# Will this change to a Trainium2 kernel pass its check?

The kernel runs 3 model parts in a row (switch, bloom560, glmedge) on the 8 cores of one Trainium2 chip. It is written with Tile and Bass and kept as a source tree under src/, which a build step joins into one file. The check builds it, runs it in the instruction-level simulator with the race detector on, and compares the outputs with a reference. The source before the change passes.

## The change

~~~diff
--- a/src/bloom560/outproj.py
+++ b/src/bloom560/outproj.py
@@ -17,8 +17,7 @@
     for lo, hi in HALVES:
         for r in range(8):
             last = nc.tensor.matmul(a.ps[:, lo:hi], a.got2[:, r, :], a.wo2[:, r, lo:hi], start=False, stop=r == 7, skip_group_check=True)
-            if r == 7 or not ticks:
-                ticks.append(k.pe(last))
+        ticks.append(k.pe(last))
     return ticks
 def norm(k, ticks):
     nc, a, pe, v, s, dve, act = k.nc, k.a, k.pe, k.nc.vector, k.nc.scalar, k.dve, k.act
--- a/src/bloom560/sections.py
+++ b/src/bloom560/sections.py
@@ -2,7 +2,8 @@
 from src.common.kernel import ACTF
 from src.common.norm import LN_EXP
 from src.common.order import finished, section
-from src.common.warm import after, touch, warm
+from src.common.stream import rest
+from src.common.warm import touch, warm
 from src.glmedge import front as glm_front
 from src.glmedge import load as glm_load
 from src.glmedge import mlp as glm_mlp
@@ -25,18 +26,18 @@
         pe="ps ident vrows wraw2 ba2 wext2 bx2 wqkv2 zall2_0 zall2_1 vt2 qa2 qb2 k2 p2 pt2 v2 nat2 zeros",
         act="ps zeros bias2 qa2 vt2 v2 s2 negm2 p2 pt2",
         dve="ps cols bias2 qb2 k2 alibi2 negm2 s2 pt2 rec2 nat2 mix2",
-        pool="strip3 zall2_1 seen",
+        pool="strip3",
     ):
         glm_front.constants(k)
         touch(k, pe="wqkv2", act="qa2 vt2 v2 p2", dve="k2 qb2 s2 mix2")
         biases = prepare.biases(k)
         warm(k, 3, 9)
-        after(k, k.nc.sync, "zall2_1")
-        load.load_up(k, (3, 4, 5, 6))
+        rest(k, "z2t")
+        load.load_up(k, (6,))
         k.dve.wait(k.nc.sync, biases)
         load.load_up(k, (2, 7))
         load.load_row_biases(k)
-        load.load_down(k, range(3))
+        load.load_down(k, range(5))
         attention.attention(k, biases)
 def feed(k):
     nc = k.nc
@@ -48,13 +49,12 @@
     ):
         gain = glm_load.load_gain(k)
         touch(k, pe="wo2 wu2_0 wu2_3 wu2_6 wu2_2 wu2_7 wd2_0 wd2_1", act="hid2", dve="z3 h3t")
+        rest(k, "mix2")
+        late = load.load_down(k, range(5, 8))
+        loaded = glm_load.load_gate_up(k) | {"g": gain}
         outproj.begin(k)
         warm(k, 2, 7)
-        arrived, *ticks = outproj.project(k)
-        k.pe.wait(nc.sync, arrived)
-        late = load.load_down(k, range(3, 8))
-        k.pe.wait(nc.sync, ticks[1])
-        loaded = glm_load.load_gate_up(k) | {"g": gain}
+        ticks = outproj.project(k)
         ready = outproj.norm(k, ticks)
         glm_front.own_rows(k)
         finished(k, k.dve, "own3")
--- a/src/common/constants.py
+++ b/src/common/constants.py
@@ -14,7 +14,6 @@
     ("ones", [128], BF),
     ("zeros", [512], BF),
     ("same16", [16], BF),
-    ("seen", [2], BF),
     ("side", [4], F32),
     ("sides", [2], F32),
 )
--- a/src/common/exchange.py
+++ b/src/common/exchange.py
@@ -26,22 +26,21 @@
             cc.wait_entry_barrier(synchronizes=[])
             masks = [get_cc_xor_peer_info(arm.logical ^ r, r, node_id_4=arm.node_id_4).peer_dma_mask for r in range(1, 8)]
             cc.wait_inc(cc.sems[0], sum(mask.bit_count() for mask in masks), acquire=[every])
-def rows_to_rank0(k, tile, every, out):
-    sync, n = k.nc.sync, tile.shape[1]
-    through_hbm = every is None
-    every = k.nc.dram_tensor(f"{tile.display_name}_all", [8, 128, n], BF) if through_hbm else every
-    rows = out[:, :].rearrange("(b r j) f -> b j r f", b=4, r=8)
-    own = lambda: sync.dma_start(out=rows[:, :, 0, :], in_=tile[:])
-    if through_hbm:
-        own()
-    def store(blocks):
-        if 0 in blocks and not through_hbm:
-            own()
+class Rows:
+    def __init__(self, k, tile, every, out):
+        self.k, self.tile, self.through_hbm = k, tile, every is None
+        self.every = k.nc.dram_tensor(f"{tile.name}_all", [8, 128, tile.shape[1]], BF) if self.through_hbm else every
+        self.rows = out[:, :].rearrange("(b r j) f -> b j r f", b=4, r=8)
+    def own(self):
+        self.k.nc.sync.dma_start(out=self.rows[:, :, 0, :], in_=self.tile[:])
+    def send(self):
+        every, hbm = self.every, self.through_hbm
+        to_rank0(self.k, self.tile[:], every[:, :, :], (lambda rank: every[rank, :, :]) if hbm else (lambda rank: every[:, rank, :]))
+    def store(self, blocks):
         for b in blocks:
-            part = every[1:, 32 * b : 32 * b + 32, :].rearrange("r j f -> j r f") if through_hbm else every[32 * b : 32 * b + 32, 1:, :]
-            sync.dma_start(out=rows[b, :, 1:, :], in_=part)
-    to_rank0(k, tile[:], every[:, :, :], (lambda rank: every[rank, :, :]) if through_hbm else (lambda rank: every[:, rank, :]))
-    return store
+            rows = slice(32 * b, 32 * b + 32)
+            part = self.every[1:, rows, :].rearrange("r j f -> j r f") if self.through_hbm else self.every[rows, 1:, :]
+            self.k.nc.sync.dma_start(out=self.rows[b, :, 1:, :], in_=part)
 def blocks_to_rank0(k, tile, every, out):
     k.nc.sync.dma_start(out=out[0:16, :], in_=tile[0:16, :])
     to_rank0(k, tile[0:16, :], every[:, :], lambda rank: every[16 * rank : 16 * rank + 16, :])
--- a/src/common/stream.py
+++ b/src/common/stream.py
@@ -19,4 +19,6 @@
 def landed(engine, *tickets):
     for sem, count in tickets:
         engine.wait_ge(sem, count)
+def rest(k, name):
+    k.stream.load(getattr(k.a, name), k.a.first_column(name)[0:1, :], k.ins["bloom560_b_o"][0:1].unsqueeze(0))
 
--- a/src/common/warm.py
+++ b/src/common/warm.py
@@ -12,7 +12,4 @@
             last = eng.activation(column(name), k.a.zeros[:, 0:1], ACTF.Copy) if eng is nc.scalar else eng.memset(column(name), 0.0)
         if names:
             c.wait(eng, c(last))
-def after(k, engine, name):
-    g = k.nc.gpsimd
-    k.pool.wait(engine, k.pool(g.tensor_copy(k.a.seen[0:1, 0:1], k.a.first_column(name)[0:1, :])))
 
--- a/src/glmedge/sections.py
+++ b/src/glmedge/sections.py
@@ -9,7 +9,7 @@
         dve="ps gate3 hid3 part3",
     ):
         k.nc.scalar.preload_act_table_set("silu_and_others")
-        touch(k, pe="w3g wd3 own3 y1b", act="x4 gate3 part3")
+        touch(k, pe="w3g own3 y1b", act="x4 gate3 part3")
         mlp.residual(k)
         warm(k, 3, 11)
         turned = mlp.turn(k)
--- a/src/schedule.py
+++ b/src/schedule.py
@@ -1,11 +1,12 @@
 from src.bloom560 import sections as bloom
-from src.common.exchange import blocks_to_rank0, exchange, on_rank0, rows_to_rank0
+from src.common.exchange import Rows, blocks_to_rank0, exchange, on_rank0
 from src.glmedge import sections as glm
 from src.switch import sections as switch
 from src.switch.fallback import fallback, read_flag
 HEADS, ROWS = "R p S t -> S p R t", "R (S j) a f -> S (R j) a f"
 def run(k):
     a = k.a
+    y0, y1 = Rows(k, a.y0b, None, k.outs[0]), Rows(k, a.y1b, a.y1all, k.outs[1])
     with k.tc.manual_schedule():
         switch.attend(k)
         exchange(k, [(a.got1[:], a.mix1[:])], rearrange=HEADS)
@@ -19,15 +20,16 @@
         halves = enumerate((a.zall2_0, a.zall2_1))
         exchange(k, [(out[:].rearrange("p r k t -> p r (k t)"), a.z2t[:, c, :, :].rearrange("p k t -> p (k t)")) for c, out in halves], repeat="R p f -> S p R f")
         bloom.attend(k)
+        y0.own()
         exchange(k, [(a.got2[:], a.mix2[:])], rearrange=HEADS)
-        store_y0 = rows_to_rank0(k, a.y0b, None, k.outs[0])
+        y0.send()
         bloom.feed(k)
         exchange(k, [(a.x4n[:], a.z4[1:32:2, :])], repeat="R j f -> S (R j) f")
-        store_y1 = rows_to_rank0(k, a.y1b, a.y1all, k.outs[1])
+        y1.send()
         glm.feed(k)
-        on_rank0(k, lambda: (store_y0(range(4)), store_y1(range(2))))
+        on_rank0(k, lambda: (y0.store(range(4)), y1.own(), y1.store(range(2))))
         exchange(k, [(a.parts3[:], a.part3[:])], rearrange="R (S j) f -> S (R j) f", sizes=dict(j=16))
         glm.finish(k)
-        on_rank0(k, lambda: store_y1(range(2, 4)))
+        on_rank0(k, lambda: y1.store(range(2, 4)))
         blocks_to_rank0(k, a.y2b, a.y2all, k.outs[2])
 
--- a/src/switch/sections.py
+++ b/src/switch/sections.py
@@ -3,7 +3,7 @@
 from src.common import columns, constants
 from src.common.norm import LN_EXP
 from src.common.order import finished, section
-from src.common.stream import landed
+from src.common.stream import landed, rest
 from src.common.warm import touch, warm
 from src.switch import attention, experts, front, load, outproj, qkv, route
 def attend(k):
@@ -99,6 +99,8 @@
         constants.build_rows(k)
         k.dve(k.nc.vector.tensor_copy(a.gm1f[:], a.gm1[:]))
         outproj.begin(k)
+        rest(k, "mix1")
+        bloom_load.load_up(k, (0, 1))
         touch(k, pe="wo1", act="sent", dve="h1", bank=6)
         ticks = outproj.project(k)
         outproj.select(k, ticks)
@@ -117,13 +119,12 @@
         touch(k, pe="compact", act="hc relu1", dve="hid1")
         warm(k, 5, 2)
         tail = k.pool(nc.gpsimd.memset(a.hid1[:, :, experts.SLOTS :], 0.0))
-        arrived = k.pe.n + 1
+        rest(k, "sent")
+        got_down = load.load_expert(k, "down")
+        bloom_load.load_out_projection(k)
+        bloom_load.load_up(k, (3, 4, 5))
         ready = experts.compaction(k)
         warm(k, 5, 3)
-        k.pe.wait(nc.sync, arrived)
-        got_down = load.load_expert(k, "down")
-        bloom_load.load_out_projection(k)
-        bloom_load.load_up(k, (0, 1))
         aside = prepare.alongside(k)
         hid = experts.gate_up(k, ready, aside)
         for _ in aside:
~~~

## Review

Nothing has been printed yet besides the change itself, which moves weight loads earlier, adds rest() and removes pool-based after(). Which source files exist, so that the memory layout, the stream class and the section order can be found?

~~~text
$ wc -l src/*
    1 src/NAME
   45 src/bloom560/attention.py
    4 src/bloom560/config.py
   24 src/bloom560/front.py
   36 src/bloom560/load.py
   35 src/bloom560/mlp.py
   52 src/bloom560/outproj.py
   23 src/bloom560/plan.py
   59 src/bloom560/prepare.py
   34 src/bloom560/qkv.py
   71 src/bloom560/sections.py
  206 src/build.py
   40 src/common/arena.py
   16 src/common/columns.py
   55 src/common/constants.py
   48 src/common/exchange.py
   26 src/common/kernel.py
   16 src/common/norm.py
   32 src/common/order.py
   92 src/common/softmax.py
   21 src/common/stream.py
   17 src/common/warm.py
    3 src/glmedge/config.py
   32 src/glmedge/front.py
   13 src/glmedge/load.py
   71 src/glmedge/mlp.py
   16 src/glmedge/plan.py
   23 src/glmedge/sections.py
   29 src/main.py
   32 src/schedule.py
   51 src/switch/attention.py
   12 src/switch/combine.py
    6 src/switch/config.py
   71 src/switch/experts.py
   48 src/switch/fallback.py
   54 src/switch/front.py
   22 src/switch/load.py
   52 src/switch/outproj.py
   44 src/switch/plan.py
   51 src/switch/qkv.py
   70 src/switch/route.py
  131 src/switch/sections.py
 1784 total
~~~

The listing showed forty-two files, among them src/common/arena.py, src/common/stream.py and the three plan.py files. How does src/common/stream.py issue a load, and which semaphore or wait does it attach to each one?

~~~text
$ cat -n src/common/stream.py | sed -n '1,21p'
1	RING = 16
2	class Stream:
3	    def __init__(self, tc):
4	        self.queue = tc.nc.sync
5	        self.ring = [tc.alloc_semaphore(f"load{i}") for i in range(RING)]
6	        self.next, self.counts, self.done = 0, [0] * RING, {}
7	    def reset(self):
8	        self.counts, self.done = [0] * RING, {}
9	    def load(self, tensor, out, in_):
10	        i = self.next
11	        self.next = (i + 1) % RING
12	        sem = self.ring[i]
13	        if self.counts[i]:
14	            self.queue.wait_ge(sem, self.counts[i])
15	        self.queue.dma_start(out=out, in_=in_).then_inc(sem, 16)
16	        self.counts[i] += 16
17	        self.done.setdefault((sem, self.counts[i]), []).append(tensor[:])
18	        return sem, self.counts[i]
19	def landed(engine, *tickets):
20	    for sem, count in tickets:
21	        engine.wait_ge(sem, count)
~~~

The listing showed src/common/arena.py with 40 lines, which by its name likely places the tiles in memory. How are the tile offsets given, and what does first_column return?

~~~text
$ cat -n src/common/arena.py | sed -n '1,40p'
1	from concourse import mybir
2	BF, F32, I32 = mybir.dt.bfloat16, mybir.dt.float32, mybir.dt.int32
3	SIZE = {BF: 2, F32: 4, I32: 4}
4	BYTES = 210_944
5	W0 = 0
6	WD2, WU2, WO2, WQ2 = 0, 65_536, 131_072, 147_456
7	A0 = 158_208
8	C0 = 206_848
9	def nbytes(free, dtype):
10	    n = SIZE[dtype]
11	    for x in free:
12	        n *= x
13	    return n
14	class Arena:
15	    def __init__(self, tc, *plans):
16	        nc = tc.nc
17	        nc.alloc_sbuf_tensor("arena", [128, BYTES], mybir.dt.uint8)
18	        base = nc.sbuf_base - BYTES
19	        self.plan = {}
20	        for plan in plans:
21	            for name, (offset, free, dtype) in plan.items():
22	                assert name not in self.plan and offset % 32 == 0 and offset + nbytes(free, dtype) <= BYTES, name
23	                self.plan[name] = (offset, free, dtype)
24	                setattr(self, name, nc.alloc_sbuf_tensor_at(name, [128, *free], dtype, offset=base + offset))
25	        self.ps = nc.alloc_psum_tensor("ps", [128, 4096], F32)
26	    def first_column(self, name):
27	        column = getattr(self, name)[:]
28	        while len(column.shape) > 2:
29	            column = column[:, 0]
30	        return column[:, 0:1]
31	    def bank(self, b, n=1, dtype=F32):
32	        view = self.ps[:, 512 * b : 512 * (b + n)]
33	        return view if dtype == F32 else view.bitcast(dtype)
34	def stack(base, *items, end=BYTES):
35	    plan, at = {}, base
36	    for name, free, dtype in items:
37	        plan[name] = (at, free, dtype)
38	        at += -(-nbytes(free, dtype) // 32) * 32
39	    assert at <= end, (items[-1][0], at, end)
40	    return plan
~~~

The listing showed src/bloom560/plan.py with 23 lines. At which offsets do the bloom560 weights wu2, wd2 and wo2 and the tiles z2t and mix2 lie, if this file gives them?

~~~text
$ cat -n src/bloom560/plan.py | sed -n '1,23p'
1	from src.common.arena import A0, BF, F32, W0, WD2, WO2, WQ2, WU2, stack
2	PLAN = {
3	    **{f"wd2_{c}": (WD2 + 8192 * c, [4, 1024], BF) for c in range(8)},
4	    **{f"wu2_{c}": (WU2 + 8192 * c, [4096], BF) for c in range(8)},
5	    **stack(WO2, ("wo2", [8, 1024], BF)),
6	    **stack(WQ2, ("wraw2", [3, 6, 128], BF), ("wqkv2", [6, 3, 128], BF), end=A0),
7	    **stack(WU2 + 16_384, ("wext2", [3, 6, 128], BF), end=WU2 + 21_504),
8	    **stack(W0 + 40_960, ("s2", [2, 1024], F32), ("p2", [2, 1024], BF), ("pt2", [2, 1024], BF), end=W0 + 57_344),
9	    **stack(W0 + 57_344, ("alibi2", [2, 1024], F32), end=WU2),
10	    **stack(
11	        A0,
12	        ("y0b", [768], BF), ("z2", [768], BF), ("z2t", [2, 6, 64], BF), ("qa2", [1024], BF), ("qb2", [1024], BF), ("k2", [1024], BF),
13	        ("vt2", [1024], BF), ("v2", [8, 2, 65], BF), ("nat2", [4, 64], BF), end=A0 + 22_016,
14	    ),
15	    **stack(A0 + 22_016, ("zall2_0", [8, 6, 64], BF), ("zall2_1", [8, 6, 64], BF), ("mix2", [8, 128], BF), ("got2", [8, 128], BF)),
16	    **stack(A0 + 22_016, ("hid2", [32, 128], BF), ("h3t", [8, 128], BF), ("z3", [1024], BF)),
17	    **stack(A0 + 38_944, ("y1b", [1024], BF), ("brow2", [2, 1024], BF), end=A0 + 45_088),
18	    **stack(
19	        A0 + 47_136,
20	        ("slope2", [2], BF), ("ga2", [6], BF), ("ba2", [6], BF), ("gx2", [6], BF), ("bx2", [6], BF), ("ga2f", [6], F32), ("gx2f", [6], F32),
21	        ("gm2", [8], BF), ("bm2", [8], BF), ("gm2f", [8], F32), ("bm2f", [8], F32), ("negm2", [16], F32), ("rec2", [8], F32), ("bias2", [4], F32), ("st2", [4, 6], F32), ("mv2", [2], F32), ("shift2", [1], F32), end=A0 + 48_160,
22	    ),
23	}
~~~

The listing showed src/glmedge/plan.py with 16 lines. At which offsets do the glmedge weights lie that the change now loads before the bloom560 output projection?

~~~text
$ cat -n src/glmedge/plan.py | sed -n '1,16p'
1	from src.common.arena import A0, BF, F32, WO2, WU2, stack
2	PLAN = {
3	    **stack(WO2, ("w3g", [2, 8, 768], BF), ("w3u", [2, 8, 768], BF), end=A0 + 22_016),
4	    **stack(WU2, ("wd3", [6, 2048], BF)),
5	    **stack(A0 + 22_016, ("part3", [2048], BF), ("parts3", [2048], BF)),
6	    **stack(A0 + 22_016, ("z4", [1024], BF)),
7	    **stack(WU2 + 24_576, ("y2all", [2048], BF), ("y1all", [8, 1024], BF), ("y2b", [2048], BF)),
8	    **stack(A0 + 30_208, ("hid3", [6, 128], BF), ("gate3", [768], F32), ("x4", [8, 128], BF), ("junk3", [512], BF), end=A0 + 38_400),
9	    **stack(A0 + 45_088, ("x4n", [1024], BF)),
10	    **stack(
11	        A0 + 38_400,
12	        ("own3", [128], BF), ("r3", [2], F32), ("g3", [2, 8], BF), ("g3f", [2, 8], F32),
13	        end=A0 + 38_944,
14	    ),
15	    **stack(A0 + 48_160, ("strip3", [240], BF)),
16	}
~~~

The listing showed src/common/order.py with 32 lines, which by its name likely holds section and finished. How does a section order its tiles against the ones before it?

~~~text
$ cat -n src/common/order.py | sed -n '1,32p'
1	from contextlib import contextmanager
2	class Counter:
3	    def __init__(self, tc, name, engine):
4	        self.sem, self.engine, self.n = tc.alloc_semaphore(name), engine, 0
5	        self.seen = {}
6	    def __call__(self, ins, by=1):
7	        ins.then_inc(self.sem, by)
8	        self.n += by
9	        return self.n
10	    def wait(self, engine, tick):
11	        if tick > self.seen.get(engine, 0):
12	            engine.wait_ge(self.sem, tick)
13	            self.seen[engine] = tick
14	    def reset(self):
15	        self.n, self.seen = 0, {}
16	def finished(k, counter, *names):
17	    k.early.setdefault((counter.sem, counter.n), []).extend(getattr(k.a, x)[:] for x in names)
18	@contextmanager
19	def section(k, name, **uses):
20	    counters = dict(pe=k.pe, act=k.act, dve=k.dve, pool=k.pool)
21	    for c in counters.values():
22	        c.reset()
23	    k.stream.reset()
24	    k.early, done = {}, {}
25	    with k.tc.tile_critical(name=name, done=done):
26	        yield
27	        for which, names in uses.items():
28	            c = counters[which]
29	            assert c.n, (name, which)
30	            done.setdefault((c.sem, c.n), []).extend(getattr(k.a, x)[:] for x in names.split())
31	        for key, tensors in (*k.early.items(), *k.stream.done.items()):
32	            done.setdefault(key, []).extend(tensors)
~~~

src/common/order.py lines 24 to 32 register, per section, a semaphore count for each named tile and pass it to tile_critical, and src/common/stream.py line 17 adds each load's own tile. The order file shows that the wait between sections is left to Tile. Which page in docs describes a critical section with done, and manual_schedule?

~~~text
$ grep -rnE 'tile_critical|manual_schedule|critical' docs
(library or docs, not printed)
~~~

What is the full order in src/bloom560/sections.py, above all the touch lists and the tickets that the down and up projections wait for?

~~~text
$ cat -n src/bloom560/sections.py | sed -n '1,71p'
1	from src.bloom560 import attention, front, load, mlp, outproj, prepare
2	from src.common.kernel import ACTF
3	from src.common.norm import LN_EXP
4	from src.common.order import finished, section
5	from src.common.warm import after, touch, warm
6	from src.glmedge import front as glm_front
7	from src.glmedge import load as glm_load
8	from src.glmedge import mlp as glm_mlp
9	from src.switch import combine
10	def begin(k):
11	    with section(
12	        k, "bloom_norm",
13	        pe="ps comb back_in ident z2 zeros",
14	        act="ps zeros y0b mv2 z2t",
15	        dve="y0b st2 mv2 z2 qa2 qb2 v2",
16	    ):
17	        touch(k, pe="comb", act="z2t", dve="y0b z2")
18	        k.act.wait(k.nc.scalar, k.act(k.nc.scalar.activation(k.a.y0b[:, 767:768], k.a.zeros[:, 0:1], ACTF.Copy)))
19	        front.norm(k, *combine.combine(k))
20	        finished(k, k.dve, "z2t", "ps")
21	        prepare.pad(k)
22	def attend(k):
23	    with section(
24	        k, "bloom_attention",
25	        pe="ps ident vrows wraw2 ba2 wext2 bx2 wqkv2 zall2_0 zall2_1 vt2 qa2 qb2 k2 p2 pt2 v2 nat2 zeros",
26	        act="ps zeros bias2 qa2 vt2 v2 s2 negm2 p2 pt2",
27	        dve="ps cols bias2 qb2 k2 alibi2 negm2 s2 pt2 rec2 nat2 mix2",
28	        pool="strip3 zall2_1 seen",
29	    ):
30	        glm_front.constants(k)
31	        touch(k, pe="wqkv2", act="qa2 vt2 v2 p2", dve="k2 qb2 s2 mix2")
32	        biases = prepare.biases(k)
33	        warm(k, 3, 9)
34	        after(k, k.nc.sync, "zall2_1")
35	        load.load_up(k, (3, 4, 5, 6))
36	        k.dve.wait(k.nc.sync, biases)
37	        load.load_up(k, (2, 7))
38	        load.load_row_biases(k)
39	        load.load_down(k, range(3))
40	        attention.attention(k, biases)
41	def feed(k):
42	    nc = k.nc
43	    with section(
44	        k, "bloom_mlp",
45	        pe="ps zeros ones brow2 ident y0b got2 wo2 z3 h3t hid2 y1b " + " ".join(f"wd2_{i}" for i in range(8)),
46	        act="ps zeros mv2 shift2 z3 h3t gm2f bm2f hid2 cols r3",
47	        dve="g3 g3f w3u",
48	    ):
49	        gain = glm_load.load_gain(k)
50	        touch(k, pe="wo2 wu2_0 wu2_3 wu2_6 wu2_2 wu2_7 wd2_0 wd2_1", act="hid2", dve="z3 h3t")
51	        outproj.begin(k)
52	        warm(k, 2, 7)
53	        arrived, *ticks = outproj.project(k)
54	        k.pe.wait(nc.sync, arrived)
55	        late = load.load_down(k, range(3, 8))
56	        k.pe.wait(nc.sync, ticks[1])
57	        loaded = glm_load.load_gate_up(k) | {"g": gain}
58	        ready = outproj.norm(k, ticks)
59	        glm_front.own_rows(k)
60	        finished(k, k.dve, "own3")
61	        gelu = mlp.up(k, ready)
62	        finished(k, k.pe, *(f"wu2_{i}" for i in range(8)))
63	        k.pe.wait(nc.sync, k.pe.n)
64	        glm_load.load_down(k)
65	        nc.scalar.preload_act_table_set(LN_EXP)
66	        glm_mlp.fold(k, loaded, "gate", range(8))
67	        done = mlp.down(k, gelu, late)
68	        warm(k, 3, 10)
69	        glm_front.scale(k, *glm_front.round_rows(k, done))
70	        finished(k, k.dve, *"ps st2 mv2 shift2 z3 h3t gm2f bm2f junk3 r3 strip3 w3g z4".split())
71	        glm_mlp.fold(k, loaded, "up", range(8))
~~~

src/glmedge/plan.py line 3 puts w3g at WO2, where src/bloom560/plan.py line 5 puts wo2, and the old feed waited on ticks[1] before load_gate_up. Hazards: w3g over wo2, w3u over y0b, early wd2 over p2/s2/alibi2. Does load_gate_up wait by itself?

~~~text
$ cat -n src/glmedge/load.py | sed -n '1,13p'
1	def load_gain(k):
2	    st, a, g = k.stream, k.a, k.ins["glmedge_g_m"]
3	    return [st.load(a.g3, a.g3[:, h, :], g[1024 * h : 1024 * h + 1024].rearrange("(p k) -> p k", p=128)) for h in range(2)]
4	def load_gate_up(k):
5	    st, a, got = k.stream, k.a, {}
6	    for name, tile in (("gate", a.w3g), ("up", a.w3u)):
7	        w = k.ins[f"glmedge_w_{name}"][:, :].rearrange("(h p k) f -> h p k f", h=2, p=128)
8	        got[name] = [st.load(tile, tile[:, h, :, :], w[h, :, :, :]) for h in range(2)]
9	    return got
10	def load_down(k):
11	    w = k.ins["glmedge_w_down"][:, :].rearrange("(k p) f -> p k f", p=128)
12	    for i in range(0, 6, 2):
13	        k.stream.load(k.a.wd3, k.a.wd3[:, i : i + 2, :], w[:, i : i + 2, :])
~~~

In src/bloom560/outproj.py, which PE instructions read wo2, y0b and brow2 in begin and project?

~~~text
$ cat -n src/bloom560/outproj.py | sed -n '1,52p'
1	from src.bloom560.config import EPS, KT
2	from src.common.arena import BF
3	from src.common.kernel import ACTF, ALU
4	from src.common.warm import warm
5	HALVES = ((0, 512), (512, 1024))
6	def row_bias(k, i, lo, start=False):
7	    return k.nc.tensor.matmul(k.a.ps[:, lo : lo + 512], k.a.ones[0:1, :], k.a.brow2[0:1, i, lo : lo + 512], start=start, stop=False, skip_group_check=True)
8	def begin(k):
9	    nc, a = k.nc, k.a
10	    for lo, _ in HALVES:
11	        row_bias(k, 0, lo, start=True)
12	    for lo, hi, at in ((0, 512, 0), (512, 768, 512), (768, 1024, 0)):
13	        nc.tensor.matmul(a.ps[:, lo:hi], a.ident[:], a.y0b[:, at : at + hi - lo], start=False, stop=False, skip_group_check=True)
14	def project(k):
15	    nc, a = k.nc, k.a
16	    ticks = []
17	    for lo, hi in HALVES:
18	        for r in range(8):
19	            last = nc.tensor.matmul(a.ps[:, lo:hi], a.got2[:, r, :], a.wo2[:, r, lo:hi], start=False, stop=r == 7, skip_group_check=True)
20	            if r == 7 or not ticks:
21	                ticks.append(k.pe(last))
22	    return ticks
23	def norm(k, ticks):
24	    nc, a, pe, v, s, dve, act = k.nc, k.a, k.pe, k.nc.vector, k.nc.scalar, k.dve, k.act
25	    warm(k, 3, 12)
26	    for i, (lo, hi) in enumerate(HALVES):
27	        pe.wait(v, ticks[i])
28	        last = v.bn_stats(out=a.st2[:, i, :], in_=a.ps[:, lo:hi])
29	    dve.wait(v, dve(last))
30	    dve.wait(s, dve(v.bn_aggr(out=a.mv2[:], in_=a.st2[:, 0:2, :])))
31	    act.wait(s, act(s.activation(a.mv2[:, 1:2], a.mv2[:, 1:2], ACTF.Ln, bias=EPS)))
32	    rstd = act(s.activation(a.mv2[:, 1:2], a.mv2[:, 1:2], ACTF.Exp, scale=-0.5))
33	    act.wait(v, rstd)
34	    shift = dve(v.scalar_tensor_tensor(a.shift2[:], a.mv2[:, 0:1], -1.0, a.mv2[:, 1:2], op0=ALU.mult, op1=ALU.mult))
35	    first = dve(v.tensor_scalar(a.z3[:, 0:512], a.ps[:, 0:512], a.mv2[:, 0:1], a.mv2[:, 1:2], op0=ALU.subtract, op1=ALU.mult))
36	    dve.wait(s, shift)
37	    second = act(s.activation(a.z3[:, 512:1024], a.ps[:, 512:1024], ACTF.Identity, bias=a.shift2[:], scale=a.mv2[:, 1:2]))
38	    dve.wait(nc.tensor, first)
39	    act.wait(nc.tensor, second)
40	    ready = {}
41	    for odd, bank, eng in ((0, 2, v), (1, 7, s)):
42	        zt = a.bank(bank, dtype=BF)
43	        for t in range(odd, KT, 2):
44	            last = nc.tensor.transpose(zt[:, 64 * (t - odd) : 64 * (t - odd) + 128], a.z3[:, t::KT], a.ident[:])
45	        pe.wait(eng, pe(last))
46	        for t in range(odd, KT, 2):
47	            tile, out, g, b = zt[:, 64 * (t - odd) : 64 * (t - odd) + 128], a.h3t[:, t, :], a.gm2f[:, t : t + 1], a.bm2f[:, t : t + 1]
48	            if odd:
49	                ready[t] = act, act(s.activation(out, tile, ACTF.Identity, bias=b, scale=g))
50	            else:
51	                ready[t] = dve, dve(v.tensor_scalar(out, tile, g, b, op0=ALU.mult, op1=ALU.add))
52	    return ready
~~~

In the Tile page, what rules hold inside a critical section with done, and does Tile add any wait between two engines of one body?

~~~text
$ cat -n docs/trainium-docs/programming-models/02-tile.md | sed -n '116,178p'
(library or docs, not printed)
~~~

load_gate_up holds no wait of its own, project reads wo2 and begin reads y0b on PE, and Tile adds no wait between two instructions of one body. In src/bloom560/mlp.py, how does down use the tickets in late, which shrinks from chunks 3 to 7 to chunks 5 to 7, and does it index chunk 3 or 4?

~~~text
$ cat -n src/bloom560/mlp.py | sed -n '1,35p'
1	from src.bloom560.config import FT, KT
2	from src.bloom560.outproj import HALVES, row_bias
3	from src.common.columns import turned
4	from src.common.kernel import ACTF
5	def up(k, ready):
6	    nc, a, pe, act, s = k.nc, k.a, k.pe, k.act, k.nc.scalar
7	    ticks = []
8	    for g in range(FT // 4):
9	        bank = a.bank(3 + g % 4)
10	        if g >= 4:
11	            act.wait(nc.tensor, ticks[g - 4])
12	        for m in range(4 * g, 4 * g + 4):
13	            for t in range(KT):
14	                if g == 0:
15	                    ready[t][0].wait(nc.tensor, ready[t][1])
16	                w = getattr(a, f"wu2_{t}")
17	                last = nc.tensor.matmul(bank[:, 128 * (m % 4) : 128 * (m % 4) + 128], w[:, 128 * m : 128 * m + 128], a.h3t[:, t, :], start=t == 0, stop=t == KT - 1)
18	        pe.wait(s, pe(last))
19	        for m in range(4 * g, 4 * g + 4):
20	            last = s.activation(a.hid2[:, m, :], bank[:, 128 * (m % 4) : 128 * (m % 4) + 128], ACTF.Gelu_apprx_tanh, bias=turned(a, "bloom560_b_up", m))
21	        ticks.append(act(last))
22	    return ticks
23	def down(k, ticks, late):
24	    nc, a = k.nc, k.a
25	    done = []
26	    for lo, hi in HALVES:
27	        row_bias(k, 1, lo)
28	        for m in range(FT):
29	            k.act.wait(nc.tensor, ticks[m // 4])
30	            if lo == 0 and m % 4 == 0 and m // 4 in late:
31	                nc.tensor.wait_ge(*late[m // 4])
32	            w = getattr(a, f"wd2_{m // 4}")
33	            last = nc.tensor.matmul(a.ps[:, lo:hi], a.hid2[:, m, :], w[:, m % 4, lo:hi], start=False, stop=m == FT - 1, skip_group_check=True)
34	        done.append(k.pe(last))
35	    return done
~~~

mlp.down indexes late by membership. Does the detector report w3g's loads against project's reads of wo2?

## Verdict

1. The change moves load_gate_up in feed from behind the wait of nc.sync on ticks[1] to before outproj.begin and removes both PE waits there.
2. Memory: wo2 starts at WO2 = 131072 and holds 8*1024*2 = 16384 bytes, to 147456. w3g starts at WO2 too and holds 2*8*768*2 = 24576 bytes, to 155648, so it covers wo2. w3u then runs to 180224 and covers y0b at 158208.
3. Readers: PE reads y0b in begin (outproj.py line 13) and wo2 in project (line 19), in the same body as the loads. The old ticks[1] came after both.
4. Now: stream.py waits only on its own ring, and load_gate_up has no other wait. Tile adds waits for work before the section, none between instructions of a body. rest on mix2 is issued in the body before project, so it cannot cover the later matmuls.
5. Closed: wd2_3 and wd2_4 end at 40960, where s2 begins. mlp.down tests membership in late.
6. Open but lighter: the name attribute of Rows.
7. Heaviest: the w3g DMA writes wo2's bytes unordered with project. Result: a data race.

Forecast: data race.

## The check

~~~text
tile_stack_switch_bloom560_glmedge.py: 40 modules, 1618 lines
E   concourse.bass_interp.WorkerRaceCondition: Worker process crashed during simulation: 2 (exit code 1), 3 (exit code 1), 4 (exit code 1), 5 (exit code 1), 6 (exit code 1), 7 (exit code 1)
E   Worker 2 raised bass_rust.RaceCondition: Single-core race (core 1)
E   WRITE(timed_kernel/w3g_236) without proper synchronization with prior op READ(timed_kernel/wo2_193) which is PE instruction #930, but this WRITE is only synchronized with PE instructions through #929. The current op is SDMA packets on HWDGE queue of SP (qSPDynamicHW) engines 0,1,2,3,4,5,6,7,8,9,10,11,12,13,14,15 (#79 on engine 0).
E   Prior Instruction I-2662 :  PE Matmult wait:S[load8]>=64 out=[dt.float32@ps_set+3584:[[4096, 1], [1, 1]]] in=[dt.bfloat16@timed_kernel/zeros_105_set:[[512, 128], [1, 1]], dt.bfloat16@timed_kernel/wo2_193_set:[[8192, 128], [1, 1]]] start_tensor_calc=True stop_tensor_calc=True tile_size=(128, 32) tile_position=(0, 0)  layer=timed_kernel
E   Current Instruction I-2679 :  SP DMACopy wait:S[load14]>=64 out=[dt.bfloat16@timed_kernel/w3g_236_set:[[12288, 128], [1, 6144]]] in=[dt.bfloat16@glmedge_w_gate_set:[[6144, 128], [1, 6144]]] queue=qSPDynamicHW mode=Copy oob_is_err=True cce_op=AluOpType.bypass single_packet=False ant_dge_precooked=True  update:S[load14]+=16 layer=timed_kernel
E   Prior READ AP: PhysicalAccessPattern(ap=[[8192, 128], [1, 1]], offset=0, dtype=dt.bfloat16, dynamic_ap_info=None, memref='timed_kernel/wo2_193', memsetref='timed_kernel/wo2_193_set', shape_register=None, bass_ap=None)
E   Current WRITE AP: PhysicalAccessPattern(ap=[[12288, 128], [1, 6144]], offset=0, dtype=dt.bfloat16, dynamic_ap_info=None, memref='timed_kernel/w3g_236', memsetref='timed_kernel/w3g_236_set', shape_register=None, bass_ap=None)
E   Shadow view of prior READ:1238
E   Shadow view of current WRITE:1268
E   Prior Instruction Traceback:
E     File "test_sim_stack_switch_bloom560_glmedge.py", line 1161, in test_tile_stack_switch_bloom560_glmedge
E       _rtest()
E     File "test_sim_stack_switch_bloom560_glmedge.py", line 867, in test_tile_stack_switch_bloom560_glmedge
E       _ret = tile_stack_switch_bloom560_glmedge_kernel(tc, ins, outs)
E     File "src/main.py:29, in tile_stack_switch_bloom560_glmedge_kernel
E       schedule__run(k)
E     File "src/schedule.py:26, in schedule__run
E       bloom560_sections__feed(k)
E     File "src/bloom560/sections.py:51, in bloom560_sections__feed
E       common_warm__touch(k, pe="wo2 wu2_0 wu2_3 wu2_6 wu2_2 wu2_7 wd2_0 wd2_1", act="hid2", dve="z3 h3t")
E     File "src/common/warm.py:9, in common_warm__touch
E       nc.tensor.matmul(k.a.bank(bank)[0:1, 0:1], column(name), k.a.zeros[:, 0:1], start=True, stop=True)
E   Current Instruction Traceback:
E     File "test_sim_stack_switch_bloom560_glmedge.py", line 1161, in test_tile_stack_switch_bloom560_glmedge
E       _rtest()
E     File "test_sim_stack_switch_bloom560_glmedge.py", line 867, in test_tile_stack_switch_bloom560_glmedge
E       _ret = tile_stack_switch_bloom560_glmedge_kernel(tc, ins, outs)
E     File "src/main.py:29, in tile_stack_switch_bloom560_glmedge_kernel
E       schedule__run(k)
E     File "src/schedule.py:26, in schedule__run
E       bloom560_sections__feed(k)
E     File "src/bloom560/sections.py:54, in bloom560_sections__feed
E       loaded = glmedge_load__load_gate_up(k) | {"g": gain}
E     File "src/glmedge/load.py:8, in glmedge_load__load_gate_up
E       got[name] = [st.load(tile, tile[:, h, :, :], w[h, :, :, :]) for h in range(2)]
E     File "src/common/stream.py:15, in load
E       self.queue.dma_start(out=out, in_=in_).then_inc(sem, 16)
E   caused by RuntimeError: in instruction I-2679: OpDebugInfo(OpDebugInfoData { op_name: None, tensorizer_id: None, filename: Some("tile_stack_switch_bloom560_glmedge.py"), lineno: Some(92), bass_funcname: Some("common_stream__Stream.load"), kernel_name: Some("test_tile_stack_switch_bloom560_glmedge:timed_kernel"), 
E   (The other workers' errors are in this exception's `raised`, and on stderr.)
1 failed
~~~

## Finding the cause

The run ended in a data race: the detector reports the w3g load against a PE read of wo2, in the printed report the touch at line 51 of src/bloom560/sections.py, which precedes project. The patch puts load_gate_up behind project with a wait of nc.sync on ticks[1], and leaves the early wd2 loads. Does the check then pass, or does another order of the change fail?

The message names a WRITE of w3g by the DMA of load_gate_up (src/bloom560/sections.py line 54, src/common/stream.py line 15) without order against a READ of wo2 by a PE matmul, which is the touch at line 51. Both tiles start at WO2 = 131072: wo2 has 16384 bytes and w3g 24576. The touch and project read wo2 in the same body as the load, where Tile puts no wait between two instructions, and the wait printed on the load is for its ring semaphore load14, not for PE. The change set this off by moving load_gate_up ahead of project and removing the wait of nc.sync on ticks[1]. PE reads y0b in begin, under w3u's bytes, without order too; begin stands before project on PE, so ticks[1], now the tick of the second half, covers it as well.

~~~diff
--- a/src/bloom560/sections.py
+++ b/src/bloom560/sections.py
@@ -51,10 +51,11 @@
         touch(k, pe="wo2 wu2_0 wu2_3 wu2_6 wu2_2 wu2_7 wd2_0 wd2_1", act="hid2", dve="z3 h3t")
         rest(k, "mix2")
         late = load.load_down(k, range(5, 8))
-        loaded = glm_load.load_gate_up(k) | {"g": gain}
         outproj.begin(k)
         warm(k, 2, 7)
         ticks = outproj.project(k)
+        k.pe.wait(nc.sync, ticks[1])
+        loaded = glm_load.load_gate_up(k) | {"g": gain}
         ready = outproj.norm(k, ticks)
         glm_front.own_rows(k)
         finished(k, k.dve, "own3")
~~~

The report on w3g against wo2 goes away, since the w3g and w3u loads now wait for the last matmul of project. The check likely passes; the lighter risk is another early load of the change, such as wu2_3 to wu2_5 in switch_experts.

~~~text
tile_stack_switch_bloom560_glmedge.py: 40 modules, 1619 lines
Relative error of output 0 in the simulator: 4.361e-03
Relative error of output 1 in the simulator: 7.084e-03
Relative error of output 2 in the simulator: 8.276e-03
1 passed
~~~

The fix was run again with one part left out at a time (lines of the changed kernel):
- src/bloom560/sections.py:54: needed; without it: E   concourse.bass_interp.WorkerRaceCondition: Worker process crashed during simulation: 1 (exit code 1), 4 (exit code 1), 8 (exit code 1)
- src/bloom560/sections.py:58: needed; without it: E   NameError: name 'loaded' is not defined

## Why

In src/bloom560/sections.py the change moved load_gate_up ahead of outproj.project and removed the wait of nc.sync on ticks[1]. The tiles w3g and wo2 both start at WO2, and PE reads wo2 in the same section; 02-tile.md states that Tile inserts no waits between instructions of a tile_critical body. The run raised RaceCondition: the DMA's w3g write was not ordered after touch's read of wo2 at line 51. With load_gate_up behind project and that wait restored, the check passed; with the early load left in too, it ended in WorkerRaceCondition. The runs do not isolate project's own reads, w3u over y0b, or the wait from the load's new place. In these runs, loading w3g over wo2 failed with no wait for the section's PE reads, and held where nc.sync first waited on the tick of project's last matmul.

Read before the verdict: src/common/stream.py:1-21, src/common/arena.py:1-40, src/bloom560/plan.py:1-23, src/glmedge/plan.py:1-16, src/common/order.py:1-32, src/bloom560/sections.py:1-71, src/glmedge/load.py:1-13, src/bloom560/outproj.py:1-52, docs/trainium-docs/programming-models/02-tile.md:116-178, src/bloom560/mlp.py:1-35.
